# Will this change to a Trainium2 kernel pass its check?

The kernel runs 3 model parts in a row (w2v, aftf, olmo1) on the 8 cores of one Trainium2 chip. It is written with Tile and Bass and kept as a source tree under src/, which a build step joins into one file. The check builds it, runs it in the instruction-level simulator with the race detector on, and compares the outputs with a reference. The source before the change passes.

## The change

~~~diff
--- a/src/common/arena.py
+++ b/src/common/arena.py
@@ -17,7 +17,7 @@
         check(plan)
         base = nc.lookup_mloc(slab).addr
         self.t = {n: nc.alloc_sbuf_tensor_at(n, list(s), t, offset=base + o) for n, (o, s, t, _, _) in plan.items()}
-        for name, shape in (("y0_root", [1280, 1024]), ("y1_root", [512, 1024]), ("y2_root0", [128, 2048]), ("y2_root1", [128, 2048])):
+        for name, shape in (("y0_root", [1280, 1024]), ("y1_root", [512, 1024]), *((f"y2_root{c}", [256, 512]) for c in range(4))):
             self.t[name] = nc.dram_tensor(name, shape, BF16)
         self.pair = [nc.alloc_psum_tensor(f"pair{i}", [128, 2, 512], F32) for i in range(PAIRS)]
     def __getitem__(self, name):
--- a/src/common/stores.py
+++ b/src/common/stores.py
@@ -4,9 +4,9 @@
     def parts(rank):
         return [(rows(dst, first, step, 32 * rank, 32), src[32 * h : 32 * h + 32, :]) for h, (first, step) in enumerate(stripes)]
     exchange.to_root(K, dst, parts)
-def send_columns(K, dst, src):
-    exchange.to_root(K, dst, lambda rank: [(dst[:, 256 * rank : 256 * rank + 256], src[:, :])])
-def store(K, out, src, row=0):
+def send_rows(K, dst, src):
+    exchange.to_root(K, dst, lambda rank: [(dst[32 * rank : 32 * rank + 32, :], src[:, :])])
+def store(K, out, src, column=0):
     with K.tc.If(K.rank == 0):
-        K.nc.sync.dma_start(out=K.outs[out][row : row + src.shape[0], :], in_=src[:, :])
+        K.nc.sync.dma_start(out=K.outs[out][:, column : column + src.shape[1]], in_=src[:, :])
 
--- a/src/olmo1/down.py
+++ b/src/olmo1/down.py
@@ -1,29 +1,43 @@
 from src.common.section import section
-from src.common.types import ALU
-def selector(K):
-    nc, f, b = K.nc, K.A["sel_f"], K.A["sel"]
-    nc.gpsimd.memset(f[:, :], 0.0)
-    nc.gpsimd.affine_select(out=f[:, :], in_=f[:, :], pattern=[[-1, 224]], compare_op=ALU.not_equal, fill=1.0, base=96, channel_multiplier=1)
-    nc.gpsimd.tensor_copy(b[:, :], f[:, :])
-def run(K, q):
+def part(K, ch):
     nc, a = K.nc, K.A
-    sel, res, hid = a["sel"], a["res3"], a[f"hid3_d{q}"]
-    with section(K, f"down_olmo1_{q}") as s:
-        for i in range(2):
-            out = a.bank(4 + 2 * i)[:, 0:256]
-            for r in range(4 if q == 0 else 0):
-                nc.tensor.matmul(out, lhsT=sel[:, 96 - 32 * r : 224 - 32 * r], rhs=res[:, 4 * i + r, :], start=r == 0, stop=False)
-                s.last(s.pe, sel, res)
-            for j in (2 * q, 2 * q + 1):
-                c = 256 * (j % 2) + 128 * i
-                for r in range(8):
-                    dn = a[f"dn{j // 4}{r // 4}"]
-                    step = nc.tensor.matmul(out, lhsT=hid[:, r, c : c + 128], rhs=dn[:, r % 4, j % 4, :], start=False, stop=j == 7 and r == 7)
-                    s.last(s.pe, hid, dn)
-            full = s.pe.tick(step)
-            if q == 3:
-                s.dve.wait(full)
-                s.free(s.dve.tick(nc.vector.tensor_copy(a[f"y3_{i}"][:, :], out)), a[f"y3_{i}"], a.pair[2 + i])
-            else:
-                s.free(full, a.pair[2 + i])
+    out = a[f"p3_s{ch}"]
+    with section(K, f"down_olmo1_{ch}") as s:
+        for half, (clock, copy) in enumerate(((s.dve, nc.vector.tensor_copy), (s.act, nc.scalar.copy))):
+            ps = a.bank(2 * half + ch % 2)
+            for n in range(2):
+                cols = slice(512 * ch + 128 * (2 * half + n), 512 * ch + 128 * (2 * half + n) + 128)
+                for j in range(8):
+                    dn, hid = a[f"dn{j // 4}{j // 2 % 2}"], a[f"hid3_s{j // 2}"]
+                    step = nc.tensor.matmul(ps[:, 256 * n : 256 * n + 256], lhsT=dn[:, j % 2, cols], rhs=hid[:, j % 2, :], start=j == 0, stop=j == 7)
+                    s.last(s.pe, dn, hid)
+            clock.wait(s.pe.tick(step))
+            dst = out[:, :, 64 * half : 64 * half + 64].rearrange("p s (n t) -> p n s t", n=2)
+            s.free(clock.tick(copy(dst, ps.rearrange("p (n s t) -> p n s t", n=2, s=8))), out, a.pair[half])
+def residual(K):
+    nc, a = K.nc, K.A
+    ps = a.half(6)[:, 0:256]
+    with section(K, "residual_olmo1") as s:
+        for n in range(8):
+            step = nc.tensor.transpose(ps[:, 32 * n : 32 * n + 32], a["y2"][0:32, 128 * n : 128 * n + 128], a["ident"][0:32, 0:32])
+        s.act.wait(s.pe.tick(step))
+        s.act.tick(nc.scalar.copy(a["y1T"][:, :], ps))
+        s.last(s.pe, a["y2"], a["ident"])
+        s.last(s.act, a["y1T"], a.pair[3])
+def total(K, ch):
+    nc, a = K.nc, K.A
+    parts, res, yT, y, ident = a[f"p3_d{ch}"], a["y1T"], a[f"y3T{ch}"], a[f"y3_{ch}"], a["ident"]
+    with section(K, f"total_olmo1_{ch}") as s:
+        ps, rows = a.bank(4)[:, 0:128], a.half(6)[0:32, 0:512]
+        nc.tensor.matmul(ps, lhsT=ident[:, :], rhs=res[:, 128 * (ch % 2) : 128 * (ch % 2) + 128], start=True, stop=False)
+        for r in range(8):
+            step = nc.tensor.matmul(ps, lhsT=ident[:, :], rhs=parts[:, r, :], start=False, stop=r == 7)
+        s.dve.wait(s.pe.tick(step))
+        s.pe.wait(s.dve.tick(nc.vector.tensor_copy(yT[:, :], ps)))
+        for n in range(4):
+            step = nc.tensor.transpose(rows[:, 128 * n : 128 * n + 128], yT[:, 32 * n : 32 * n + 32], ident[:, :])
+        s.dve.wait(s.pe.tick(step))
+        s.dve.tick(nc.vector.tensor_copy(y[:, :], rows))
+        s.last(s.pe, parts, res, ident, yT)
+        s.last(s.dve, y, a.pair[2], a.pair[3])
 
--- a/src/olmo1/enter.py
+++ b/src/olmo1/enter.py
@@ -23,9 +23,5 @@
             copy = (nc.vector.tensor_copy, nc.scalar.copy)[half]
             step = copy(z3[:, 4 * half : 4 * half + 4, :], ps[:, 0:128].rearrange("p (k t) -> p k t", k=4))
             s.free(clock.tick(step), z3, a.pair[2])
-        for h in range(2):
-            step = nc.vector.tensor_copy(a["y2c"][:, 4 * h : 4 * h + 4, :].rearrange("p s n -> p (s n)"), a["y2"][0:32, :])
-        s.dve.tick(step)
         s.last(s.pe, z, a["ident"])
-        s.last(s.dve, a["y2"], a["y2c"])
 
--- a/src/olmo1/fold.py
+++ b/src/olmo1/fold.py
@@ -1,25 +1,29 @@
 from src.common.section import section
-from src.common.types import ACTF, ALU
+from src.common.types import ALU
 class Fold:
     def __init__(self, K, c):
-        self.K, self.c, self.i, self.added = K, c, 0, []
+        self.K, self.c, self.i, self.scaled, self.added = K, c, 0, [], []
         self.todo = [(w, k) for w in ("up", "gate") for k in range(8)]
     def into(self, s, _):
-        self.s, self.added = s, []
+        self.s = s
     def step(self):
-        if self.i == len(self.todo):
-            return
-        (w, k), a, s = self.todo[self.i], self.K.A, self.s
-        low, high, g, t = a[f"{w}{self.c}0"], a[f"{w}{self.c}1"], a["vec3"], a[f"ft{self.c}{self.i % 2}"]
-        nc = self.K.nc
-        s.act.wait(*self.added[-2:-1])
-        done = s.act.tick(nc.scalar.activation(out=t[:, :], in_=high[:, k, :], func=ACTF.Copy, scale=g[:, 8 + k : 9 + k]))
-        s.dve.wait(done)
-        step = nc.vector.scalar_tensor_tensor(out=low[:, k, :], in0=low[:, k, :], scalar=g[:, k : k + 1], in1=t[:, :], op0=ALU.mult, op1=ALU.add)
-        self.added.append(s.dve.tick(step))
-        s.last(s.act, high, g, t)
+        if self.i < len(self.todo):
+            self.scaled.append(self.scale(*self.todo[self.i]))
+        if 0 < self.i <= len(self.todo):
+            self.add(*self.todo[self.i - 1])
+        self.i += 1
+    def scale(self, w, k):
+        s, a, nc = self.s, self.K.A, self.K.nc
+        high, g, t = a[f"{w}{self.c}1"], a["vec3"], a[f"ft{self.c}{self.i % 3}"]
+        s.last(s.dve, high, g, t)
+        s.dve.wait(*self.added[-2:-1])
+        return s.dve.tick(nc.vector.tensor_scalar(out=t[:, :], in0=high[:, k, :], scalar1=g[:, 8 + k : 9 + k], scalar2=None, op0=ALU.mult))
+    def add(self, w, k):
+        s, a, nc = self.s, self.K.A, self.K.nc
+        low, g, t = a[f"{w}{self.c}0"], a["vec3"], a[f"ft{self.c}{(self.i - 1) % 3}"]
+        s.dve.wait(self.scaled[self.i - 1])
         s.last(s.dve, low, g, t)
-        self.i += 1
+        self.added.append(s.dve.tick(nc.vector.scalar_tensor_tensor(out=low[:, k, :], in0=low[:, k, :], scalar=g[:, k : k + 1], in1=t[:, :], op0=ALU.mult, op1=ALU.add)))
 def steps(K, fold, n):
     with section(K, f"fold{fold.c}{fold.i}") as s:
         fold.into(s, None)
--- a/src/olmo1/load.py
+++ b/src/olmo1/load.py
@@ -13,9 +13,8 @@
 def down(K, *names):
     loads = []
     for n in names:
-        c, r = int(n[-2]), int(n[-1])
-        rows = K.ins["olmo1_w_down"][:, :].rearrange("(r c p j) n -> p r c j n", r=8, c=2, j=4)[:, 4 * r : 4 * r + 4, c]
-        for i in range(4):
-            loads.append((K.A[n], K.A[n][:, i, :, :], rows[:, i]))
+        c, j = int(n[-2]), int(n[-1])
+        rows = K.ins["olmo1_w_down"][512 * c : 512 * c + 512, :].rearrange("(p j) n -> p j n", j=4)
+        loads.append((K.A[n], K.A[n][:, :, :], rows[:, 2 * j : 2 * j + 2, :]))
     return loads
 
--- a/src/olmo1/plan.py
+++ b/src/olmo1/plan.py
@@ -2,23 +2,23 @@
 KB = 1024
 AT = {"gate00": 0, "gate01": 8, "up00": 46, "up01": 54, "gate10": 86, "gate11": 8, "up10": 16, "up11": 54}
 SPAN = {"gate00": (2, 15), "up00": (2, 15), "gate01": (2, 8), "up01": (2, 8), "gate10": (10, 16), "up10": (11, 16), "gate11": (9, 15), "up11": (9, 15)}
-DOWN = {"dn00": (70, 13), "dn01": (78, 13), "dn10": (26, 15), "dn11": (156, 16)}
+DOWN = {"dn00": (70, 13), "dn01": (78, 13), "dn10": (165, 16), "dn11": (26, 16)}
 PLAN = {
     **{n: (o * KB, (128, 8, 512), BF16, *SPAN[n]) for n, o in AT.items()},
-    **{n: (o * KB, (128, 4, 4, 256), BF16, since, 17) for n, (o, since) in DOWN.items()},
-    **{f"ft0{i}": ((16 + 2 * i) * KB, (128, 512), F32, 6, 8) for i in range(2)},
-    **{f"ft1{i}": ((62 + 2 * i) * KB, (128, 512), F32, 12, 15) for i in range(2)},
+    **{n: (o * KB, (128, 2, 2048), BF16, since, 17) for n, (o, since) in DOWN.items()},
+    **{f"ft0{i}": ((16 + i) * KB, (128, 512), BF16, 6, 9) for i in range(3)},
+    **{f"ft1{i}": ((62 + i) * KB, (128, 512), BF16, 12, 15) for i in range(3)},
     "z3_s": (67 * KB, (128, 8, 32), BF16, 15, 16),
     "z3_d": (135 * KB, (128, 8, 256), BF16, 11, 16),
-    "sel": (44 * KB, (32, 224), BF16, 14, 17),
-    "sel_f": (45 * KB, (32, 224), F32, 14, 14),
-    "y2c": (102 * KB, (32, 8, 256), BF16, 15, 16),
-    "res3": (122 * KB, (32, 8, 256), BF16, 15, 17),
     **{f"hid3_s{q}": ((62 + q) * KB, (128, 2, 256), BF16, 16, 17) for q in range(4)},
-    **{f"hid3_d{q}": ((127, 165, 0, 8)[q] * KB, (128, 8, 512), BF16, 16, 17) for q in range(4)},
     "sg0": (193 * KB, (128, 256), F32, 16, 16),
     "sg1": (194 * KB, (128, 256), F32, 16, 16),
-    **{f"y3_{i}": (66 * KB + 512 * i, (128, 256), BF16, 17, 17) for i in range(2)},
+    "y1T": (66 * KB, (128, 256), BF16, 15, 17),
+    **{f"p3_s{ch}": ((102, 104, 114, 116)[ch] * KB, (128, 8, 128), BF16, 17, 17) for ch in range(4)},
+    **{f"p3_d{ch}": ((127 + 2 * ch) * KB, (128, 8, 128), BF16, 16, 17) for ch in range(4)},
+    **{f"y3T{ch}": (67 * KB + 512 + 256 * (ch % 2), (128, 128), BF16, 17, 17) for ch in range(2)},
+    **{f"y3T{ch}": (66 * KB + 512 + 256 * (ch % 2), (128, 128), BF16, 17, 17) for ch in (2, 3)},
+    **{f"y3_{ch}": ((121 + ch) * KB, (32, 512), BF16, 17, 17) for ch in range(4)},
     "vec3": (197 * KB + 320, (128, 16), F32, 0, 15),
     "vec3_b": (197 * KB + 384, (128, 16), BF16, 0, 5),
 }
--- a/src/schedule.py
+++ b/src/schedule.py
@@ -54,14 +54,12 @@
         project.columns(K, A)
         gather(K, "hA_d", "hA_s")
         attend.steps(K, both, 4)
-        fold = olmo1_fold.Fold(K, 0)
         mlp.run(K, A, range(4), loads=olmo1_load.gate_up(K, "up00", "up01", "gate00", "gate01"))
-        mlp.run(K, A, downs=range(4), beside=fold, every=2)
+        mlp.run(K, A, downs=range(4))
         scatter(K, "pA_d0", "pA_s0")
-        mlp.run(K, A, downs=range(4, 8), beside=fold, every=2)
+        mlp.run(K, A, downs=range(4, 8))
         pA = scatter(K, "pA_d1", "pA_s1", later=True)
         attend.steps(K, both, 5)
-        olmo1_fold.steps(K, fold, 4)
         pA()
         scatter(K, "mixB_d", "mixB_s")
         aftf_load.cast(K)
@@ -75,11 +73,13 @@
         project.columns(K, B)
         x1()
         gather(K, "hB_d", "hB_s")
-        olmo1_fold.steps(K, fold, 8)
+        fold = olmo1_fold.Fold(K, 0)
+        olmo1_fold.steps(K, fold, 5)
         warm.run(K, 40)
         mix.run(K, aftf_load.late(K))
         scatter(K, "mix2_d", "mix2_s")
-        mlp.run(K, B, (0, 1), loads=olmo1_load.gate_up(K, "up10", "up11", "gate11"))
+        olmo1_fold.steps(K, fold, 8)
+        mlp.run(K, B, (0, 1))
         project.matmuls(K, P)
         project.norm(K, P)
         mlp.run(K, B, (2,))
@@ -87,52 +87,54 @@
             project.columns(K, p)
             gather(K, p.hd, p.h)
         stores.send_stripes(K, a["y0_root"], w2v.A.stripes, a["yA"])
+        olmo1_fold.steps(K, fold, 4)
+        load_(K, "olmo1_1", olmo1_load.gate_up(K, "up10", "up11", "gate11"))
         mlp.run(K, B, (3,), (0, 1))
     fold = olmo1_fold.Fold(K, 1)
     with exchange.round_of(K, 5, "p2_0_d0", "p2_0_d1", "z3_d", "pB_d0", "pB_d1"):
-        mlp.run(K, C, range(4), range(4), beside=fold, every=2, loads=olmo1_load.gate_up(K, "gate10"))
+        mlp.run(K, C, range(4), range(4), loads=olmo1_load.gate_up(K, "gate10") + olmo1_load.down(K, "dn00", "dn01"))
         scatter(K, "p2_0_d0", "p2_0_s0")
-        mlp.run(K, C, downs=range(4, 8), beside=fold, every=2)
+        olmo1_fold.steps(K, fold, 9)
+        mlp.run(K, C, downs=range(4, 8))
         scatter(K, "p2_0_d1", "p2_0_s1")
-        mlp.run(K, B, downs=(2, 3, 4), beside=fold, every=2)
+        mlp.run(K, B, downs=(2, 3, 4))
         finish.run(K, C, ("stg2", 2))
         olmo1_enter.run(K, a["y2"])
-        mlp.run(K, B, downs=(5, 6), beside=fold, every=2)
+        mlp.run(K, B, downs=(5, 6))
         olmo1_enter.columns(K)
         z3 = gather(K, "z3_d", "z3_s", later=True)
-        mlp.run(K, B, downs=(7,), beside=fold, loads=olmo1_load.down(K, "dn00", "dn01"))
-        mlp.run(K, D, range(4), beside=fold)
+        mlp.run(K, B, downs=(7,))
+        mlp.run(K, D, range(4))
+        down.residual(K)
         olmo1_fold.steps(K, fold, 8)
+        mlp.run(K, D, downs=range(8))
         z3()
         scatter(K, "pB_d0", "pB_s0")
         scatter(K, "pB_d1", "pB_s1")
-    with exchange.round_of(K, 3, "hid3_d0", "hid3_d1", "res3"):
-        scatter(K, "res3", "y2c")
-        down.selector(K)
-        for q in range(2):
-            gateup.quarter(K, q)
-            gather(K, f"hid3_d{q}", f"hid3_s{q}")
-    with exchange.round_of(K, 8, "hid3_d2", "hid3_d3", "p2_1_d0", "p2_1_d1", "y0_root", "y1_root", "y2_root0", "y2_root1"):
-        for q in range(2, 4):
-            gateup.quarter(K, q)
-            gather(K, f"hid3_d{q}", f"hid3_s{q}")
-        mlp.run(K, D, downs=range(8))
-        load_(K, "olmo1_late", olmo1_load.down(K, "dn10", "dn11"))
+    load_(K, "olmo1_2", olmo1_load.down(K, "dn10", "dn11"))
+    names = [f"p3_d{c}" for c in range(4)] + [f"y2_root{c}" for c in range(4)]
+    with exchange.round_of(K, 12, "p2_1_d0", "p2_1_d1", "y0_root", "y1_root", *names):
         scatter(K, "p2_1_d0", "p2_1_s0")
         scatter(K, "p2_1_d1", "p2_1_s1")
+        gateup.quarter(K, 0)
+        gateup.quarter(K, 1)
         finish.run(K, B)
-        for q in range(4):
-            down.run(K, q)
-            if q == 2:
-                stores.send_stripes(K, a["y0_root"], w2v.B.stripes, a["yB"])
-        for i in range(2):
-            stores.send_columns(K, a[f"y2_root{i}"], a[f"y3_{i}"])
+        stores.send_stripes(K, a["y0_root"], w2v.B.stripes, a["yB"])
+        gateup.quarter(K, 2)
+        gateup.quarter(K, 3)
         finish.run(K, D)
         stores.send_stripes(K, a["y1_root"], ((0, 1), (256, 1)), a["y2"])
+        for c in range(5):
+            if c < 4:
+                down.part(K, c)
+                scatter(K, f"p3_d{c}", f"p3_s{c}")
+            if c:
+                down.total(K, c - 1)
+                stores.send_rows(K, a[f"y2_root{c - 1}"], a[f"y3_{c - 1}"])
     stores.store(K, 0, a["y0_root"])
-    for i in range(2):
-        stores.store(K, 2, a[f"y2_root{i}"], 128 * i)
     stores.store(K, 1, a["y1_root"])
+    for c in range(4):
+        stores.store(K, 2, a[f"y2_root{c}"], 512 * c)
 def gather(K, dst, src, later=False):
     return exchange.gather(K, K.A[dst][:, :, :], K.A[src][:, :, :], later)
 def scatter(K, dst, src, later=False):
--- a/src/shards.py
+++ b/src/shards.py
@@ -5,5 +5,5 @@
     SPEC |= {_l + "w_" + n: COLS for n in "qkv"} | {_l + "b_" + n: VEC for n in "qkv"}
 SPEC |= {"w2v_w_up": COLS, "w2v_b_up": VEC, "w2v_w_down": ROWS}
 SPEC |= {"aftf_w_mup": COLS, "aftf_b_mup": VEC, "aftf_w_mdown": ROWS}
-SPEC |= {"olmo1_w_gate": COLS, "olmo1_w_up": COLS, "olmo1_w_down": COLS}
+SPEC |= {"olmo1_w_gate": COLS, "olmo1_w_up": COLS, "olmo1_w_down": ROWS}
 
~~~

## Review

The diff rewrites the order of sections in src/schedule.py and the tile lifetimes in src/olmo1/plan.py. What does the unchanged part of src/schedule.py show about the rounds, the sections and the order before the olmo1 tail?

~~~text
$ cat -n src/schedule.py | sed -n '1,80p'
1	from src.aftf import enter, mix, near
2	from src.aftf import groups as aftf_groups
3	from src.aftf import load as aftf_load
4	from src.aftf import plan as aftf_plan
5	from src.common import arena, consts, exchange, finish, mlp, project, stores, warm
6	from src.common.context import Kernel
7	from src.olmo1 import down, gateup
8	from src.olmo1 import enter as olmo1_enter
9	from src.olmo1 import fold as olmo1_fold
10	from src.olmo1 import load as olmo1_load
11	from src.olmo1 import plan as olmo1_plan
12	from src.w2v import attend, load, qkv
13	from src.w2v import enter as w2v_enter
14	from src.w2v import config as w2v
15	from src.w2v import plan as w2v_plan
16	from src.w2v.groups import GROUP
17	PLAN = {**consts.PLAN, **w2v_plan.PLAN, **aftf_plan.PLAN, **olmo1_plan.PLAN}
18	def run(tc, ins, outs):
19	    nc = tc.nc
20	    with nc.sbuf_tensor("arena", [128, arena.SIZE // 4], arena.F32) as slab:
21	        K = Kernel(tc, ins, outs, arena.Arena(nc, slab, PLAN))
22	        with tc.manual_schedule():
23	            stages(K)
24	def stages(K):
25	    a, load_ = K.A, K.stream.issue
26	    A, B, (C, D), P = GROUP["A"], GROUP["B"], aftf_groups.STRIPES, aftf_groups.PROJECT
27	    load_(K, "first", load.first(K))
28	    K.read_rank()
29	    load.norm_vectors(K)
30	    consts.make(K)
31	    load_(K, "heads", load.entered(K) + load.heads(K) + aftf_load.positions(K) + load.kept(K))
32	    load.other_vectors(K)
33	    with exchange.round_of(K, 6, "h0_1", "mixA_d", "mixB_d", "hA_d", "pA_d0", "pA_d1"):
34	        load.cast(K, 0, 16)
35	        w2v_enter.run(K)
36	        gather(K, "h0_1", "h0_s")
37	        load.biases(K)
38	        load.cast(K, 16, 39)
39	        near.weigh(K)
40	        qkv.run(K, 0)
41	        near.flip(K)
42	        load.residual(K)
43	        qkv.run(K, 1, load.second(K) + aftf_load.early(K))
44	        aftf_load.vectors(K)
45	        olmo1_load.vectors(K)
46	        aftf_load.biases(K)
47	        both = attend.Attend(K, (w2v.A, w2v.B))
48	        attend.steps(K, both, 12)
49	        scatter(K, "mixA_d", "mixA_s")
50	        olmo1_load.cast(K)
51	        attend.steps(K, both, 4)
52	        project.matmuls(K, A)
53	        project.norm(K, A)
54	        project.columns(K, A)
55	        gather(K, "hA_d", "hA_s")
56	        attend.steps(K, both, 4)
57	        fold = olmo1_fold.Fold(K, 0)
58	        mlp.run(K, A, range(4), loads=olmo1_load.gate_up(K, "up00", "up01", "gate00", "gate01"))
59	        mlp.run(K, A, downs=range(4), beside=fold, every=2)
60	        scatter(K, "pA_d0", "pA_s0")
61	        mlp.run(K, A, downs=range(4, 8), beside=fold, every=2)
62	        pA = scatter(K, "pA_d1", "pA_s1", later=True)
63	        attend.steps(K, both, 5)
64	        olmo1_fold.steps(K, fold, 4)
65	        pA()
66	        scatter(K, "mixB_d", "mixB_s")
67	        aftf_load.cast(K)
68	    with exchange.round_of(K, 6, "x1_d", "hB_d", "mix2_d", "h2_d0", "h2_d1", "y0_root"):
69	        finish.run(K, A, ("stg2", 0))
70	        enter.run(K, a["yA"])
71	        project.matmuls(K, B)
72	        project.columns(K, aftf_groups.ENTER)
73	        x1 = gather(K, "x1_d", "x1_s", later=True)
74	        project.norm(K, B)
75	        project.columns(K, B)
76	        x1()
77	        gather(K, "hB_d", "hB_s")
78	        olmo1_fold.steps(K, fold, 8)
79	        warm.run(K, 40)
80	        mix.run(K, aftf_load.late(K))
~~~

The rounds carry buffer names and a count, and every section so far is called through other modules, so the schedule alone does not show waits. The new src/olmo1/down.py in the diff imports section and uses s.last, s.free and raw clock waits: how does section in src/common/section.py turn those into orders between engines?

~~~text
$ cat -n src/common/section.py | sed -n '1,80p'
1	from contextlib import contextmanager
2	ENGINES = ("tensor", "scalar", "vector", "gpsimd")
3	def whole(t):
4	    return t[tuple(slice(None) for _ in t.shape)]
5	class Clock:
6	    def __init__(self, section, engine, sem):
7	        self.section, self.engine, self.sem, self.n, self.seen = section, engine, sem, 0, {}
8	    def tick(self, step):
9	        step.then_inc(self.sem, 1)
10	        self.n += 1
11	        return self, self.n
12	    def wait(self, *marks):
13	        for clock, n in marks:
14	            if clock.section is self.section and self.seen.get(clock, 0) < n:
15	                self.seen[clock] = n
16	                self.engine.wait_ge(clock.sem, n)
17	class Section:
18	    def __init__(self, nc, sems, done):
19	        self.done, self.at_end, self.loads = done, {}, {}
20	        self.sp = Clock(self, nc.sync, None)
21	        self.clocks = [Clock(self, getattr(nc, e), sem) for e, sem in zip(ENGINES, sems)]
22	        self.pe, self.act, self.dve, self.pool = self.clocks
23	    def free(self, mark, *tensors):
24	        self.done.setdefault((mark[0].sem, mark[1]), []).extend(map(whole, tensors))
25	    def last(self, clock, *tensors):
26	        for t in tensors:
27	            self.at_end[clock, t.name] = t
28	    def close(self):
29	        for (clock, _), t in self.at_end.items():
30	            self.free((clock, clock.n), t)
31	        for c in self.clocks:
32	            if c.n:
33	                self.done.setdefault((c.sem, c.n), [])
34	@contextmanager
35	def section(K, name):
36	    done = {}
37	    with K.nc.named_scope(name), K.tc.tile_critical(name=name, done=done):
38	        s = Section(K.nc, K.sems, done)
39	        yield s
40	        s.close()
~~~

Lines 12 to 16 of section.py drop any wait on a mark of an earlier section, so orders between sections rest on the done map handed to tile_critical. The diff merges two rounds into one of 12 buffers with to_root transfers: how does src/common/exchange.py, named in the diff's stores hunk, count and wait per round?

~~~text
$ cat -n src/common/exchange.py | sed -n '1,80p'
1	from contextlib import contextmanager
2	from concourse import mybir
3	from concourse.replica_groups import get_cc_xor_peer_info
4	from src.common.section import whole
5	from src.common.types import CORES, GROUPS
6	@contextmanager
7	def round_of(K, transfers, *filled):
8	    outs = [whole(K.A[n]) for n in filled]
9	    with K.tc.collective(replica_groups=GROUPS, shared_outs=outs, sems=transfers) as cc:
10	        K.round = (cc, iter(cc.sems))
11	        yield
12	        assert next(K.round[1], None) is None, "the round has transfers left"
13	def send(K, dst, src, later, **how):
14	    cc, sems = K.round
15	    arrived = next(sems)
16	    with K.nc.named_scope("send_" + src.tensor.name):
17	        inc = cc.remote_dma_broadcast_einops(dst, src, remote_sem=arrived, **how)
18	        if later:
19	            return lambda: cc.wait_inc(arrived, inc, acquire=[dst], block_collective=True)
20	        cc.wait_inc(arrived, inc, acquire=[dst])
21	def gather(K, dst, src, later=False):
22	    flat = src if len(src.shape) == 2 else src.rearrange("p k t -> p (k t)")
23	    return send(K, dst, flat, later, repeat="R p c -> S p R c")
24	def scatter(K, dst, src, later=False):
25	    return send(K, dst, src, later, rearrange="R p S c -> S p R c")
26	def to_root(K, dst, parts):
27	    cc, sems = K.round
28	    arrived = next(sems)
29	    for place, src in parts(0):
30	        K.nc.gpsimd.dma_start(out=place, in_=src)
31	    for arm in K.tc.SwitchCoreId([mybir.EngineType.Pool], n=128):
32	        rank = arm.logical % CORES
33	        if rank:
34	            peer = get_cc_xor_peer_info(arm.logical, rank)
35	            for place, src in parts(rank):
36	                cc.remote_dma(place, src, remote_sem=arrived, pid=peer.peer_pid, routing_id=peer.peer_routing_id, dma_engine_mask=peer.peer_dma_mask)
37	        else:
38	            masks = [get_cc_xor_peer_info(arm.logical + r, r).peer_dma_mask for r in range(1, CORES)]
39	            cc.wait_entry_barrier(synchronizes=[whole(dst)])
40	            cc.wait_inc(arrived, len(parts(0)) * sum(m.bit_count() for m in masks), acquire=[whole(dst)])
~~~

The diff's first hunk is in src/common/arena.py and runs check(plan) over fixed offsets: does that check compare real bytes and stage spans of tiles that share addresses, and what do the bank and half helpers there map?

~~~text
$ cat -n src/common/arena.py | sed -n '1,60p'
1	from src.common.types import BF16, F32
2	SIZE = 207 * 1024
3	PAIRS = 4
4	def width(shape, dtype):
5	    n = 4 if dtype == F32 else 2
6	    for d in shape[1:]:
7	        n *= d
8	    return n
9	def check(plan):
10	    rows = [(o, o + width(s, t), a, b, n) for n, (o, s, t, a, b) in plan.items()]
11	    for i, (lo, hi, a, b, n) in enumerate(rows):
12	        assert hi <= SIZE and lo % 32 == 0, f"{n} ends at {hi}"
13	        for lo2, hi2, a2, b2, n2 in rows[:i]:
14	            assert hi <= lo2 or hi2 <= lo or b < a2 or b2 < a, f"{n} and {n2} share bytes in stages {max(a, a2)}..{min(b, b2)}"
15	class Arena:
16	    def __init__(self, nc, slab, plan):
17	        check(plan)
18	        base = nc.lookup_mloc(slab).addr
19	        self.t = {n: nc.alloc_sbuf_tensor_at(n, list(s), t, offset=base + o) for n, (o, s, t, _, _) in plan.items()}
20	        for name, shape in (("y0_root", [1280, 1024]), ("y1_root", [512, 1024]), ("y2_root0", [128, 2048]), ("y2_root1", [128, 2048])):
21	            self.t[name] = nc.dram_tensor(name, shape, BF16)
22	        self.pair = [nc.alloc_psum_tensor(f"pair{i}", [128, 2, 512], F32) for i in range(PAIRS)]
23	    def __getitem__(self, name):
24	        return self.t[name]
25	    def bank(self, i):
26	        return self.pair[i // 2][:, i % 2, :]
27	    def half(self, i):
28	        return self.pair[i // 2][:, i % 2, :].bitcast(BF16)
~~~

The round lines show one semaphore per transfer and the arena check compares bytes only against hand-written stage spans, so a span that lags the new order would hide an overlap. The bank helper maps pair i from banks 2i and 2i+1. Which tiles in every plan file lie at the offsets that the new olmo1 plan uses, and with which spans?

~~~text
$ grep -rnE 'KB|^ +\*\*\{|^ +"[a-z0-9_A-Z]+": \(|^(AT|SPAN|DOWN|PLAN)' src
src/olmo1/plan.py:2:KB = 1024
src/olmo1/plan.py:3:AT = {"gate00": 0, "gate01": 8, "up00": 46, "up01": 54, "gate10": 86, "gate11": 8, "up10": 16, "up11": 54}
src/olmo1/plan.py:4:SPAN = {"gate00": (2, 15), "up00": (2, 15), "gate01": (2, 8), "up01": (2, 8), "gate10": (10, 16), "up10": (11, 16), "gate11": (9, 15), "up11": (9, 15)}
src/olmo1/plan.py:5:DOWN = {"dn00": (70, 13), "dn01": (78, 13), "dn10": (26, 15), "dn11": (156, 16)}
src/olmo1/plan.py:6:PLAN = {
src/olmo1/plan.py:7:    **{n: (o * KB, (128, 8, 512), BF16, *SPAN[n]) for n, o in AT.items()},
src/olmo1/plan.py:8:    **{n: (o * KB, (128, 4, 4, 256), BF16, since, 17) for n, (o, since) in DOWN.items()},
src/olmo1/plan.py:9:    **{f"ft0{i}": ((16 + 2 * i) * KB, (128, 512), F32, 6, 8) for i in range(2)},
src/olmo1/plan.py:10:    **{f"ft1{i}": ((62 + 2 * i) * KB, (128, 512), F32, 12, 15) for i in range(2)},
src/olmo1/plan.py:11:    "z3_s": (67 * KB, (128, 8, 32), BF16, 15, 16),
src/olmo1/plan.py:12:    "z3_d": (135 * KB, (128, 8, 256), BF16, 11, 16),
src/olmo1/plan.py:13:    "sel": (44 * KB, (32, 224), BF16, 14, 17),
src/olmo1/plan.py:14:    "sel_f": (45 * KB, (32, 224), F32, 14, 14),
src/olmo1/plan.py:15:    "y2c": (102 * KB, (32, 8, 256), BF16, 15, 16),
src/olmo1/plan.py:16:    "res3": (122 * KB, (32, 8, 256), BF16, 15, 17),
src/olmo1/plan.py:17:    **{f"hid3_s{q}": ((62 + q) * KB, (128, 2, 256), BF16, 16, 17) for q in range(4)},
src/olmo1/plan.py:18:    **{f"hid3_d{q}": ((127, 165, 0, 8)[q] * KB, (128, 8, 512), BF16, 16, 17) for q in range(4)},
src/olmo1/plan.py:19:    "sg0": (193 * KB, (128, 256), F32, 16, 16),
src/olmo1/plan.py:20:    "sg1": (194 * KB, (128, 256), F32, 16, 16),
src/olmo1/plan.py:21:    **{f"y3_{i}": (66 * KB + 512 * i, (128, 256), BF16, 17, 17) for i in range(2)},
src/olmo1/plan.py:22:    "vec3": (197 * KB + 320, (128, 16), F32, 0, 15),
src/olmo1/plan.py:23:    "vec3_b": (197 * KB + 384, (128, 16), BF16, 0, 5),
src/schedule.py:17:PLAN = {**consts.PLAN, **w2v_plan.PLAN, **aftf_plan.PLAN, **olmo1_plan.PLAN}
src/common/consts.py:2:KB = 1024
src/common/consts.py:3:PLAN = {
src/common/consts.py:4:    "ident": (203 * KB, (128, 128), BF16, 0, 17),
src/common/consts.py:5:    "power": (203 * KB + 256, (128, 8), F32, 0, 17),
src/common/consts.py:6:    "warm": (203 * KB + 288, (128, 8), F32, 0, 0),
src/common/consts.py:7:    "ones": (204 * KB, (1, 512), BF16, 0, 17),
src/common/consts.py:8:    "ident_f": (64 * KB + 512, (128, 128), F32, 0, 0),
src/aftf/plan.py:2:KB = 1024
src/aftf/plan.py:3:PLAN = {
src/aftf/plan.py:4:    "pos": (42 * KB, (128, 4, 512), BF16, 0, 9),
src/aftf/plan.py:5:    "nearT": (156 * KB + 256, (128, 1280), BF16, 0, 10),
src/aftf/plan.py:6:    "wq2": (22 * KB, (128, 8, 128), BF16, 0, 10),
src/aftf/plan.py:7:    "wk2": (24 * KB, (128, 8, 128), BF16, 0, 10),
src/aftf/plan.py:8:    "wv2": (20 * KB, (128, 8, 128), BF16, 0, 10),
src/aftf/plan.py:9:    "wup2": (26 * KB, (128, 8, 512), BF16, 0, 14),
src/aftf/plan.py:10:    "wdn2": (34 * KB, (128, 4, 1024), BF16, 0, 14),
src/aftf/plan.py:11:    "wo2": (70 * KB, (128, 8, 1024), BF16, 8, 12),
(116 lines in all)
~~~

The listing was cut after src/aftf/plan.py line 11; it showed up00 at 46 KB, wup2 at 26 KB and wo2 at 70 KB to stage 12. The tiles of stages 15 to 17 decide who lies under p3_d, p3_s, y3_ and dn10. What offsets and spans do the remaining lines of src/aftf/plan.py give?

~~~text
$ cat -n src/aftf/plan.py | sed -n '1,70p'
1	from src.common.types import BF16, F32
2	KB = 1024
3	PLAN = {
4	    "pos": (42 * KB, (128, 4, 512), BF16, 0, 9),
5	    "nearT": (156 * KB + 256, (128, 1280), BF16, 0, 10),
6	    "wq2": (22 * KB, (128, 8, 128), BF16, 0, 10),
7	    "wk2": (24 * KB, (128, 8, 128), BF16, 0, 10),
8	    "wv2": (20 * KB, (128, 8, 128), BF16, 0, 10),
9	    "wup2": (26 * KB, (128, 8, 512), BF16, 0, 14),
10	    "wdn2": (34 * KB, (128, 4, 1024), BF16, 0, 14),
11	    "wo2": (70 * KB, (128, 8, 1024), BF16, 8, 12),
12	    "x1_s": (123 * KB + 512, (128, 8, 64), BF16, 8, 10),
13	    "x1_d": (135 * KB, (128, 8, 512), BF16, 7, 10),
14	    "heT": (62 * KB, (128, 512), BF16, 10, 10),
15	    "hvT": (63 * KB, (128, 512), BF16, 10, 10),
16	    "sig": (64 * KB, (128, 512), BF16, 10, 10),
17	    "heN": (65 * KB, (128, 4, 128), BF16, 10, 10),
18	    "hvN": (66 * KB, (128, 4, 128), BF16, 10, 10),
19	    "rden": (114 * KB, (128, 512), F32, 10, 10),
20	    "mix2_s": (119 * KB, (128, 8, 64), BF16, 10, 12),
21	    "mix2_d": (120 * KB, (128, 8, 64), BF16, 10, 12),
22	    "xC": (110 * KB, (64, 1024), F32, 8, 15),
23	    "zg2": (205 * KB, (64, 1024), BF16, 8, 15),
24	    **{f"h2_s{h}": (124 * KB + 512 + 512 * h, (128, 8, 32), BF16, 12, 14) for h in range(2)},
25	    **{f"h2_d{h}": ((127 + 4 * h) * KB, (128, 8, 256), BF16, 10, 14) for h in range(2)},
26	    **{f"hid2_{h}": ((155 + 2 * h) * KB, (128, 4, 256), BF16, 14, 14) for h in range(2)},
27	    **{f"p2_{h}_s{j}": ((165 + 8 * h + 2 * j) * KB, (128, 8, 128), BF16, 14, 15) for h in range(2) for j in range(2)},
28	    **{f"p2_{h}_d{j}": ((169 + 8 * h + 2 * j) * KB, (128, 8, 128), BF16, 10, 15) for h in range(2) for j in range(2)},
29	    "y2": (42 * KB, (64, 1024), BF16, 15, 17),
30	    "bo2": (199 * KB, (64, 1024), BF16, 5, 8),
31	    "bd2": (201 * KB, (64, 1024), BF16, 5, 15),
32	    "vec2": (197 * KB + 160, (128, 40), F32, 0, 15),
33	    "vec2_b": (198 * KB, (128, 40), BF16, 0, 7),
34	    "stg2": (197 * KB + 512, (128, 3, 16), F32, 4, 15),
35	    "negmax": (198 * KB + 512, (128, 8), F32, 0, 10),
36	    "bkrow": (198 * KB + 128, (1, 128), BF16, 0, 10),
37	}
~~~

src/aftf/plan.py showed p2_0_s0 to p2_0_d1 at 165 to 173 KB up to stage 15, under dn10, and wup2 at 26 KB up to stage 14, under dn11. It did not settle 102 to 135 KB. Which w2v tiles in src/w2v/plan.py, imported at schedule.py line 15, lie there in stages 14 to 17?

~~~text
$ cat -n src/w2v/plan.py | sed -n '1,80p'
1	from src.common.types import BF16, F32
2	KB = 1024
3	PLAN = {
4	    **{f"xt{t}": ((46 + 2 * t) * KB, (128, 1024), BF16, 0, 0) for t in range(5)},
5	    "xe1": (56 * KB, (80, 1024), BF16, 0, 0),
6	    "h0_s": (58 * KB, (128, 8, 80), BF16, 0, 1),
7	    "h0_0": (0, (128, 8, 640), BF16, 0, 1),
8	    "h0_1": (10 * KB, (128, 8, 640), BF16, 0, 1),
9	    "wq1": (121 * KB, (128, 8, 128), BF16, 0, 1),
10	    "wk1": (123 * KB, (128, 8, 128), BF16, 0, 1),
11	    "wv1": (125 * KB, (128, 8, 128), BF16, 0, 1),
12	    "vT": (190 * KB, (128, 640), BF16, 1, 1),
13	    "qA": (135 * KB, (128, 512), BF16, 1, 6),
14	    "qB": (136 * KB, (128, 768), BF16, 1, 6),
15	    "kT": (137 * KB + 512, (128, 1280), BF16, 1, 6),
16	    "v": (140 * KB, (128, 10, 128), BF16, 1, 6),
17	    "p0": (142 * KB + 512, (128, 640), BF16, 2, 6),
18	    "p1": (142 * KB + 1792, (128, 640), BF16, 2, 6),
19	    "p2": (142 * KB + 3072, (128, 640), BF16, 2, 6),
20	    "p3": (142 * KB + 4352, (128, 640), BF16, 2, 6),
21	    **{f"pT{i}": ((181 * KB, 147 * KB + 512)[i // 2] + 4480 * (i % 2), (128, 5, 448), BF16, 2, 6) for i in range(4)},
22	    "wo1": (70 * KB, (128, 8, 1024), BF16, 0, 7),
23	    "wup1": (86 * KB, (128, 8, 512), BF16, 0, 9),
24	    "wdn1": (94 * KB, (128, 4, 1024), BF16, 0, 11),
25	    "xA": (102 * KB, (64, 1024), F32, 0, 8),
26	    "xB": (106 * KB, (96, 1024), F32, 0, 13),
27	    "xAb": (110 * KB, (64, 1024), BF16, 0, 1),
28	    "xBb": (112 * KB, (96, 1024), BF16, 0, 1),
29	    "mixA_s": (114 * KB, (128, 8, 64), BF16, 2, 4),
30	    "mixA_d": (115 * KB, (128, 8, 64), BF16, 0, 4),
31	    "mixB_s": (116 * KB, (128, 8, 96), BF16, 3, 7),
32	    "mixB_d": (117 * KB + 512, (128, 8, 96), BF16, 0, 7),
33	    "hA_s": (121 * KB, (128, 8, 64), BF16, 4, 6),
34	    "hB_s": (122 * KB, (128, 8, 96), BF16, 7, 9),
35	    "hA_d": (127 * KB, (128, 8, 512), BF16, 0, 6),
36	    "hB_d": (143 * KB, (128, 8, 768), BF16, 7, 9),
37	    "hidA": (159 * KB, (128, 4, 512), BF16, 6, 6),
38	    "hidB": (159 * KB, (128, 4, 768), BF16, 9, 11),
39	    **{f"pA_s{h}": (165 * KB + 4096 * h, (128, 8, 256), BF16, 6, 8) for h in range(2)},
40	    **{f"pA_d{h}": (173 * KB + 4096 * h, (128, 8, 256), BF16, 0, 8) for h in range(2)},
41	    **{f"pB_s{h}": (181 * KB + 6144 * h, (128, 8, 384), BF16, 11, 13) for h in range(2)},
42	    **{f"pB_d{h}": (143 * KB + 6144 * h, (128, 8, 384), BF16, 11, 13) for h in range(2)},
43	    "yA": (193 * KB, (64, 1024), BF16, 8, 10),
44	    "yB": (195 * KB, (96, 1024), BF16, 13, 14),
45	    "vec1_b": (199 * KB, (128, 40), BF16, 0, 1),
46	    "vec1": (197 * KB, (128, 40), F32, 0, 13),
47	    "bo1": (66 * KB, (96, 1024), BF16, 0, 1),
48	    "bd1": (68 * KB, (96, 1024), BF16, 0, 13),
49	    "st1": (62 * KB + 512, (128, 6, 16), F32, 0, 1),
50	    "stg1": (197 * KB + 768, (128, 2, 16), F32, 4, 13),
51	    "att1": (63 * KB, (128, 20, 4), F32, 2, 6),
52	    "zg": (64 * KB, (96, 1024), BF16, 4, 7),
53	}
~~~

src/w2v/plan.py ends pB_d and the other w2v tiles under 102 to 155 KB by stage 14, so by bytes and stages they collide with none of the new tiles there. Open: a ft tile scaled in one fold section is added in the next, where section.py line 14 drops the mark. What does the library say of tile_critical and its done map?

~~~text
$ grep -rnE 'tile_critical|same.engine|shared_outs|block_collective|alloc_sbuf_tensor_at' docs
(library or docs, not printed)
~~~

The grep in docs/ pointed to docs/trainium-docs/programming-models/02-tile.md lines 118 to 170: Tile puts no waits between the instructions of a critical body, even on one engine, and with done= it orders, at the body's edges, tensors that alloc_sbuf_tensor_at put on the same bytes under distinct names. What exactly does an entry marked in done promise, and which accesses does the next section wait for?

~~~text
$ cat -n docs/trainium-docs/programming-models/02-tile.md | sed -n '116,174p'
(library or docs, not printed)
~~~

The page says that Tile holds later code back to the done value where it depends on what the body did with a listed tile, that a tile under several keys waits for all, and that instructions inside one body need own waits. So the ft tiles across fold sections are ordered. The diff moves loads onto K.stream.issue: which code issues loads, on which engine, and with which waits or counts?

~~~text
$ grep -rnE 'issue|dma_start|loads|beside|class |\.sems|alloc_semaphore|wait_ge|DEPTH|sync\b' src/common
src/common/section.py:5:class Clock:
src/common/section.py:16:                self.engine.wait_ge(clock.sem, n)
src/common/section.py:17:class Section:
src/common/section.py:19:        self.done, self.at_end, self.loads = done, {}, {}
src/common/section.py:20:        self.sp = Clock(self, nc.sync, None)
src/common/section.py:38:        s = Section(K.nc, K.sems, done)
src/common/arena.py:15:class Arena:
src/common/stream.py:3:class Stream:
src/common/stream.py:5:        self.ring = [tc.alloc_semaphore(f"load{i}") for i in range(RING)]
src/common/stream.py:7:    def put(self, K, s, loads, *marks):
src/common/stream.py:9:        for tensor, dst, src in loads:
src/common/stream.py:11:            n = s.loads.get(sem.num, 0)
src/common/stream.py:13:                K.nc.sync.wait_ge(sem, n)
src/common/stream.py:14:            s.loads[sem.num] = n + 16
src/common/stream.py:15:            K.nc.sync.dma_start(out=dst, in_=src).then_inc(sem, 16)
src/common/stream.py:18:    def issue(self, K, name, loads):
src/common/stream.py:20:            self.put(K, s, loads)
src/common/mlp.py:6:class Banks:
src/common/mlp.py:47:def run(K, p, ups=(), downs=(), beside=None, loads=(), every=1):
src/common/mlp.py:51:        if beside:
src/common/mlp.py:52:            beside.into(s, (4,))
src/common/mlp.py:56:                    K.stream.put(K, s, loads, (s.pe, 1))
src/common/mlp.py:57:                if beside and banks.i % every == 0:
src/common/mlp.py:58:                    beside.step()
src/common/exchange.py:10:        K.round = (cc, iter(cc.sems))
src/common/exchange.py:30:        K.nc.gpsimd.dma_start(out=place, in_=src)
src/common/context.py:6:class Kernel:
src/common/context.py:17:        self.sems = [self.tc.alloc_semaphore("steps_" + e) for e in ENGINES]
src/common/context.py:19:        self.rank = self.nc.sync.partition_id()
src/common/stores.py:11:        K.nc.sync.dma_start(out=K.outs[out][row : row + src.shape[0], :], in_=src[:, :])
~~~

The grep showed loads issued on nc.sync from a ring of semaphores in stream.py lines 5 to 15, with mlp.py line 56 adding a mark of PE. Line 12 was not printed. The dn10 load now follows the round of 5 transfers directly, on bytes of the sent p2_0_s0. How does the page on Tile order the source and the shared_outs of remote DMAs?

~~~text
$ grep -rnE 'shared_outs|remote_dma|remote DMA|local_sem|wait_inc|sems=' docs/trainium-docs/programming-models/02-tile.md
(library or docs, not printed)
~~~

The page lines named local_sem, sends and TileCollectiveContext in concourse/tile.py, and asked that a wait_inc be traced behind the core's own sends in its set and ahead of the next collective that shares its replica groups and stream or takes its semaphore; they did not say when a sent source is free. In lib/concourse/tile.py, what do the lines on sources, shared_outs and the limit of sems say for dn10 over p2_0_s0 and for the 12 transfers?

~~~text
$ grep -rnE 'local_sem|shared_outs|sems\b.*(limit|most|at least|len|int)|still (being )?read|reads? (of )?(its|the) source|finished reading' lib/concourse/tile.py
(library or docs, not printed)
~~~

The tile.py lines show that a local_sem= slot can count a core's own sends once their sources were read (line 738), and that the asserts at lines 980 and 1076 refuse a destination whose tensor is not among the declared shared_outs; they showed no limit on sems. Open remain that limit, stream.py's ring, the gateup body and the tolerance for bf16 rounding. Does the changed kernel pass as the closed hazards suggest?

## Verdict

1. The change shards w_down by rows, scatters partial sums instead of gathering hid3, merges two rounds, and runs the fold on DVE with three bf16 buffers.
2. Fold: ACT-to-DVE waits ordered it before. Now scale(i) waits for add(i-3), the previous reader of ft[i % 3], and add(i-1) waits for scale(i-1). section.py line 14 drops marks of earlier sections; there s.last lists ft, and Tile makes later code that depends on that use wait for the listed value (02-tile.md line 153). Steps 5+8+4 and 9+8 each give 17, enough for 16 scales and the trailing add.
3. Stale spans: gate01 and up01 say stage 8, but gate11, up11 and up10 are now issued after the last steps of fold 0, and Tile orders, at the edges of section bodies, aliases that alloc_sbuf_tensor_at placed under distinct names (line 154).
4. Bytes: p3_d at 127-135 KB follows h2_d (stage 14); dn10 at 165 KB follows p2_0, dn11 at 26 KB follows wup2. The round lists p3_d in its shared_outs; release of the sent p2_0_s is likely Tile's (tile.py line 711).
5. Round: 2 scatters, 2 send_stripes, 4 scatters and 4 send_rows make 12, matching exchange.py line 12. Scatter c precedes send_rows c-1 on every core, so no cycle shows.
6. Values: row order 512c+4p+j is unchanged, and residual chunk ch % 2 matches the doubled y2.
7. Weighing most, still open: bf16 rounding of ft and p3, likely within tolerance; also the sems limit, stream ring and gateup body.

Forecast: passes.

## The check

~~~text
tile_stack_w2v_aftf_olmo1.py: 37 modules, 1225 lines
Relative error of output 0 in the simulator: 3.564e-03
Relative error of output 1 in the simulator: 4.761e-03
Relative error of output 2 in the simulator: 5.818e-03
1 passed
~~~

## What the pass rests on

The check passed with relative errors of 3.6e-03, 4.8e-03 and 5.8e-03, so rounding was no danger; the other open points did no harm in that run. The fold's wait of DVE on its own scale seems to carry the most. The earlier docs grep pointed to 02-vector-engine.md lines 325 and 355: do same-engine reads after writes need a semaphore?

~~~text
$ cat -n docs/trainium-docs/engines/02-vector-engine.md | sed -n '318,358p'
(library or docs, not printed)
~~~

The changed src/olmo1/fold.py now holds both waits. Which exact lines carry the wait on scaled and the wait on added, so that one can be taken away alone?

~~~text
$ cat -n src/olmo1/fold.py | sed -n '1,40p'
1	from src.common.section import section
2	from src.common.types import ALU
3	class Fold:
4	    def __init__(self, K, c):
5	        self.K, self.c, self.i, self.scaled, self.added = K, c, 0, [], []
6	        self.todo = [(w, k) for w in ("up", "gate") for k in range(8)]
7	    def into(self, s, _):
8	        self.s = s
9	    def step(self):
10	        if self.i < len(self.todo):
11	            self.scaled.append(self.scale(*self.todo[self.i]))
12	        if 0 < self.i <= len(self.todo):
13	            self.add(*self.todo[self.i - 1])
14	        self.i += 1
15	    def scale(self, w, k):
16	        s, a, nc = self.s, self.K.A, self.K.nc
17	        high, g, t = a[f"{w}{self.c}1"], a["vec3"], a[f"ft{self.c}{self.i % 3}"]
18	        s.last(s.dve, high, g, t)
19	        s.dve.wait(*self.added[-2:-1])
20	        return s.dve.tick(nc.vector.tensor_scalar(out=t[:, :], in0=high[:, k, :], scalar1=g[:, 8 + k : 9 + k], scalar2=None, op0=ALU.mult))
21	    def add(self, w, k):
22	        s, a, nc = self.s, self.K.A, self.K.nc
23	        low, g, t = a[f"{w}{self.c}0"], a["vec3"], a[f"ft{self.c}{(self.i - 1) % 3}"]
24	        s.dve.wait(self.scaled[self.i - 1])
25	        s.last(s.dve, low, g, t)
26	        self.added.append(s.dve.tick(nc.vector.scalar_tensor_tensor(out=low[:, k, :], in0=low[:, k, :], scalar=g[:, k : k + 1], in1=t[:, :], op0=ALU.mult, op1=ALU.add)))
27	def steps(K, fold, n):
28	    with section(K, f"fold{fold.c}{fold.i}") as s:
29	        fold.into(s, None)
30	        for _ in range(n):
31	            fold.step()
~~~

Line 325 reports stale reads measured on trn2, in the default relaxed ordering mode, between back-to-back DVE ops without a semaphore; a semaphore, another DVE op between them or forced strict ordering took them away. fold.py lines 19 and 24 are the two waits. Within one section, two instructions stand between scale(i-1) and add(i-1), but just one for the first and the last pair. Which docs/ lines say how the race detector treats accesses of one engine with other instructions between them?

~~~text
$ grep -rnE '[Rr]ace detector.*(same.engine|one engine|program order|same queue|in order|DVE|Vector)|(same.engine|one engine).*[Rr]ace detector|RaceCondition' docs
(library or docs, not printed)
~~~

The two lines from docs/ concern DMA overlap and PSUM collisions, so they did not show how the detector treats one engine. Which lines under lib/ say whether the race detector counts program order within one engine as an order between a write and a later read?

~~~text
$ grep -rnE '[Rr]ace.detector.*(same|order|engine|pipelin)|(same.engine|one engine|program order|pipelined).*[Rr]ac(e|y)|detect_race|RaceCondition' lib/concourse
(library or docs, not printed)
~~~

The grep placed the detector's stub in lib/concourse/race_detector.pyi, with its error classes at lines 41 to 54 and a docstring ending near line 141; it did not state the rule for one engine. Do the lines between say whether a same-engine write and read need a semaphore?

~~~text
$ cat -n lib/concourse/race_detector.pyi | sed -n '36,115p'
(library or docs, not printed)
~~~

The stub lists error classes but did not state the rule for one engine; the docs page leaves it to raw Bass code to write such a semaphore itself. Line 24 of fold.py waits on one where scale and add stand in the same section. Does the run report a race once that line alone is taken away?

Line 24 of src/olmo1/fold.py makes add(i-1), where both stand in one section, wait on the vector engine for scale(i-1), which wrote the ft tile that add(i-1) reads. Before the change ACT scaled and DVE waited for it; now both run on DVE, and Tile adds no waits between the instructions of a tile_critical body. Without the line, in section fold00 the order is scale(0), scale(1), add(0), and nothing orders add(0) behind the write of ft00. The kernel should likely fail in the run with a data race on ft00 between two vector instructions.

~~~diff
--- a/src/olmo1/fold.py
+++ b/src/olmo1/fold.py
@@ -21,7 +21,6 @@
     def add(self, w, k):
         s, a, nc = self.s, self.K.A, self.K.nc
         low, g, t = a[f"{w}{self.c}0"], a["vec3"], a[f"ft{self.c}{(self.i - 1) % 3}"]
-        s.dve.wait(self.scaled[self.i - 1])
         s.last(s.dve, low, g, t)
         self.added.append(s.dve.tick(nc.vector.scalar_tensor_tensor(out=low[:, k, :], in0=low[:, k, :], scalar=g[:, k : k + 1], in1=t[:, :], op0=ALU.mult, op1=ALU.add)))
 def steps(K, fold, n):
~~~

Data race: the build should succeed and the race detector should raise RaceCondition on ft00, between the tensor_scalar of line 20 that writes it and the scalar_tensor_tensor of line 26 that reads it, likely in section fold00.

~~~text
tile_stack_w2v_aftf_olmo1.py: 37 modules, 1224 lines
E   concourse.bass_interp.WorkerRaceCondition: Worker process crashed during simulation: 1 (exit code 1), 2 (exit code 1), 3 (exit code 1), 4 (exit code 1), 5 (exit code 1), 6 (exit code 1), 7 (exit code 1)
E   Worker 1 raised bass_rust.RaceCondition: Single-core race (core 0)
E   READ(timed_kernel/ft00_213) without proper synchronization with prior op WRITE(timed_kernel/ft00_213) which is DVE instruction #157, but this READ is only synchronized with DVE instructions through #156.
E   Prior Instruction I-1563 : DVE TensorScalarPtr wait:S[DMAHOSTGEN0_88]>=16 out=[dt.bfloat16@timed_kernel/ft00_213_set:[[512, 128], [1, 512]]] in=[dt.bfloat16@timed_kernel/up01_204_set:[[4096, 128], [1, 512]], dt.float32@timed_kernel/vec3_244_set+8:[[16, 128], [1, 1]]] op0=AluOpType.mult reverse0=False op1=AluOpType.bypass reverse1=False apply_transpose=False is_tensor_scalar_addr=False is_scalar_tensor_tensor=False is_tensor_tensor_scan=False negate_second_output=False  update:S[steps_vector]++1 layer=timed_kernel/fold00
E   Current Instruction I-1565 : DVE TensorScalarPtr wait:S[load0]>=64 out=[dt.bfloat16@timed_kernel/up00_203_set:[[4096, 128], [1, 512]]] in=[dt.bfloat16@timed_kernel/up00_203_set:[[4096, 128], [1, 512]], dt.float32@timed_kernel/vec3_244_set:[[16, 128], [1, 1]], dt.bfloat16@timed_kernel/ft00_213_set:[[512, 128], [1, 512]]] op0=AluOpType.mult reverse0=False op1=AluOpType.add reverse1=False apply_transpose=False is_tensor_scalar_addr=False is_scalar_tensor_tensor=True is_tensor_tensor_scan=False negate_second_output=False  update:S[steps_vector]++1 layer=timed_kernel/fold00
E   Prior WRITE AP: PhysicalAccessPattern(ap=[[512, 128], [1, 512]], offset=0, dtype=dt.bfloat16, dynamic_ap_info=None, memref='timed_kernel/ft00_213', memsetref='timed_kernel/ft00_213_set', shape_register=None, bass_ap=None)
E   Current READ AP: PhysicalAccessPattern(ap=[[512, 128], [1, 512]], offset=0, dtype=dt.bfloat16, dynamic_ap_info=None, memref='timed_kernel/ft00_213', memsetref='timed_kernel/ft00_213_set', shape_register=None, bass_ap=None)
E   Shadow view of prior WRITE:1002
E   Shadow view of current READ:1002
E   Prior Instruction Traceback:
E     File "test_sim_stack_w2v_aftf_olmo1.py", line 1161, in test_tile_stack_w2v_aftf_olmo1
E       _rtest()
E     File "test_sim_stack_w2v_aftf_olmo1.py", line 867, in test_tile_stack_w2v_aftf_olmo1
E       _ret = tile_stack_w2v_aftf_olmo1_kernel(tc, ins, outs)
E     File "src/main.py:6, in tile_stack_w2v_aftf_olmo1_kernel
E       schedule__run(tc, ins, outs)
E     File "src/schedule.py:23, in schedule__run
E       schedule__stages(K)
E     File "src/schedule.py:77, in schedule__stages
E       olmo1_fold__steps(K, fold, 5)
E     File "src/olmo1/fold.py:30, in olmo1_fold__steps
E       fold.step()
E     File "src/olmo1/fold.py:11, in step
E       self.scaled.append(self.scale(*self.todo[self.i]))
E     File "src/olmo1/fold.py:20, in scale
E       return s.dve.tick(nc.vector.tensor_scalar(out=t[:, :], in0=high[:, k, :], scalar1=g[:, 8 + k : 9 + k], scalar2=None, op0=common_types__ALU.mult))
E   Current Instruction Traceback:
E     File "test_sim_stack_w2v_aftf_olmo1.py", line 1161, in test_tile_stack_w2v_aftf_olmo1
E       _rtest()
E     File "test_sim_stack_w2v_aftf_olmo1.py", line 867, in test_tile_stack_w2v_aftf_olmo1
E       _ret = tile_stack_w2v_aftf_olmo1_kernel(tc, ins, outs)
E     File "src/main.py:6, in tile_stack_w2v_aftf_olmo1_kernel
E       schedule__run(tc, ins, outs)
E     File "src/schedule.py:23, in schedule__run
E       schedule__stages(K)
E     File "src/schedule.py:77, in schedule__stages
E       olmo1_fold__steps(K, fold, 5)
E     File "src/olmo1/fold.py:30, in olmo1_fold__steps
E       fold.step()
E     File "src/olmo1/fold.py:13, in step
...
E     File "src/olmo1/fold.py:25, in add
E       self.added.append(s.dve.tick(nc.vector.scalar_tensor_tensor(out=low[:, k, :], in0=low[:, k, :], scalar=g[:, k : k + 1], in1=t[:, :], op0=common_types__ALU.mult, op1=common_types__ALU.add)))
E   caused by RuntimeError: in instruction I-1565: OpDebugInfo(OpDebugInfoData { op_name: None, tensorizer_id: None, filename: Some("tile_stack_w2v_aftf_olmo1.py"), lineno: Some(741), bass_funcname: Some("olmo1_fold__Fold.add"), kernel_name: Some("test_tile_stack_w2v_aftf_olmo1:timed_kernel/fold00"), 
E   (The other workers' errors are in this exception's `raised`, and on stderr.)
1 failed
~~~

## Why

In src/olmo1/fold.py the scale that writes an ft tile and the add that reads it now both run on DVE. Where both stand in one section, line 24 makes the add wait on steps_vector for the scale's tick. With that line alone removed, the run raised RaceCondition in fold00: the add's read of ft00 was synchronized with DVE instructions only through #156, while the scale that wrote it was #157. For a pair in different sections, section.py line 14 drops the mark; the runs do not isolate what orders that pair, nor line 19's wait, the merged round or the new addresses.

In these versions, the check passed where each add whose scale stood in the same section waited for its tick, whether ACT or DVE scaled, and failed where that wait was gone.

Read before the verdict: src/schedule.py:1-80, src/common/section.py:1-80, src/common/exchange.py:1-80, src/common/arena.py:1-60, src/aftf/plan.py:1-70, src/w2v/plan.py:1-80, docs/trainium-docs/programming-models/02-tile.md:116-174.
